# Will this change to a Trainium2 kernel pass its check?

The kernel runs 3 model parts in a row (gemma1b, dsv2, olmo1) on the 8 cores of one Trainium2 chip. It is written with Tile and Bass and kept as a source tree under src/, which a build step joins into one file. The check builds it, runs it in the instruction-level simulator with the race detector on, and compares the outputs with a reference. The source before the change passes.

## The change

~~~diff
--- a/src/common/consts.py
+++ b/src/common/consts.py
@@ -18,15 +18,17 @@
     "turn32": (CONST + 1024, [128, 128], BF16),
     "turn64": (CONST + 1280, [128, 128], BF16),
     "gain": (CONST + 1536, [128, ROWS], F32),
-    "mask1": (CONST + 1920, [128, 384], BF16),
-    "mask2": (CONST + 2688, [128, 2, 256], BF16),
-    "cos2": (CONST + 3712, [128, 256], BF16),
-    "sin2": (CONST + 4224, [128, 256], BF16),
-    "pos": (CONST + 4736, [128, 4], F32),
+    "mask1": (CONST + 1920, [128, 2, 384], BF16),
+    "mask2": (CONST + 3456, [128, 2, 256], BF16),
+    "cos2": (CONST + 4480, [128, 256], BF16),
+    "sin2": (CONST + 4992, [128, 256], BF16),
+    "pos": (CONST + 5504, [128, 6], F32),
     "eps": (CONST + 7424, [128, 4], F32),
     "ones32": (CONST + 7456, [128, 1], F32),
-    "cos1": (CONST + 4768, [128, 48], BF16),
-    "sin1": (CONST + 4864, [128, 48], BF16),
+    "cos1": (CONST + 5536, [128, 48], BF16),
+    "sin1": (CONST + 5632, [128, 48], BF16),
+    "cosq": (CONST + 5728, [128, 192], BF16),
+    "sinq": (CONST + 6112, [128, 192], BF16),
     "y0t": (CONST + 6528, [128, 9, 48], BF16),
 }
 EPS = [1152 * 1e-6, 256 * 1e-6, 2048 * 1e-6, 512 * 1e-6]
--- a/src/common/setup.py
+++ b/src/common/setup.py
@@ -8,8 +8,9 @@
 TEMPS = {
     "grow": (AT, [128, 128], BF16),
     "key1": (AT + 256, [128, 8, 48], I32),
-    "late": (AT + 1792, [128, 384], F32),
+    "late": (AT + 8448, [128, 2, 384], F32),
     "own": (AT + 3328, [128, 2, 128], BF16),
+    "query": (AT + 7424, [128, 2, 2, 128], BF16),
     "turns": (AT + 3840, [128, 256], F32),
     "grow2": (AT + 4864, [128, 128], BF16),
     "key2": (AT + 5120, [128, 8, 32], I32),
@@ -30,7 +31,9 @@
     for i, name in enumerate(("cos", "sin")):
         mine = ins["gemma1b_" + name].rearrange("(j c) d -> c j d", c=8)[bass.ds(pid, 1), :, :]
         nc.sync.dma_start(t.own[:48, i, :], mine.rearrange("o j d -> (o j) d"))
-    nc.sync.dma_start(c.pos[:, 2:4], t.where[:, bass.ds(pid * 2 + 2, 2)])
+        tiles = ins["gemma1b_" + name].rearrange("(s k p) d -> s p k d", s=2, p=96)
+        nc.sync.dma_start(t.query[:96, i, :, :], tiles[bass.ds(pid % 2, 1), :, :, :].rearrange("o p k d -> (o p) k d"))
+    nc.sync.dma_start(c.pos[:, 2:6], t.where[:, bass.ds(pid * 4 + 2, 4)])
 def load_rest(nc, ins, c, t):
     nc.gpsimd.iota(t.key1[:], [[1, 8], [8, 48]], base=0, channel_multiplier=0)
     nc.gpsimd.dma_start(t.turns[:], t.tables[:, 128:384])
@@ -52,7 +55,7 @@
             dve.up(nc.vector.tensor_scalar(c.gain[:, at : at + count], got[:, at - first : at - first + count], added, factor, ALU.add, ALU.mult))
 def fill_first(nc, lanes, arena, c, t):
     b = arena.banks
-    uses = [c.eps, c.ident, c.ones, c.ident32, c.gain, c.cos1, c.sin1, t.grow, t.own, b[0], b[2]]
+    uses = [c.eps, c.ident, c.ones, c.ident32, c.gain, c.cos1, c.sin1, c.cosq, c.sinq, t.grow, t.own, t.query, b[0], b[2]]
     with lanes.section("setup", uses) as s:
         pe, act, dve = s.pe, s.act, s.dve
         nc.vector.memset(c.ones[:], 1.0)
@@ -63,21 +66,27 @@
         rows = pe.up(nc.tensor.transpose(half(b[0])[:, 0:LATER], t.grow[:LATER, :], c.ident[:LATER, :LATER]))
         for i in range(2):
             last = nc.tensor.transpose(half(b[2])[:, 64 * i : 64 * i + 48], t.own[:48, i, :], c.ident[:48, :48])
+            for k in range(2):
+                at = 128 + 192 * i + 96 * k
+                last = nc.tensor.transpose(half(b[2])[:, at : at + 96], t.query[:96, i, k, :], c.ident[:96, :96])
         own = pe.up(last)
         nc.scalar.wait_ge(pe.sem, own)
         nc.scalar.copy(c.cos1[:], half(b[2])[:, 0:48])
-        act.up(nc.scalar.copy(c.sin1[:], half(b[2])[:, 64:112]))
+        nc.scalar.copy(c.sin1[:], half(b[2])[:, 64:112])
+        nc.scalar.copy(c.cosq[:], half(b[2])[:, 128:320])
+        act.up(nc.scalar.copy(c.sinq[:], half(b[2])[:, 320:512]))
         nc.vector.wait_ge(pe.sem, rows)
         gains(nc, dve, c, half(b[0]), 0, LATER)
 def mask(nc, lanes, c, t):
     with lanes.section("setup.mask", [c.mask1, c.pos, t.key1, t.late]) as s:
         dve = s.dve
         key = t.key1[:].rearrange("p c j -> p (c j)")
-        late = dve.up(nc.vector.tensor_scalar(t.late[:], key, c.pos[:, 2:3], None, ALU.is_gt))
-        nc.vector.wait_ge(dve.sem, late)
-        out = dve.up(nc.vector.scalar_tensor_tensor(t.late[:], key, c.pos[:, 3:4], t.late[:], ALU.is_le, ALU.add))
-        nc.vector.wait_ge(dve.sem, out)
-        dve.up(nc.vector.tensor_scalar(c.mask1[:], t.late[:], FAR, None, ALU.mult))
+        for g in range(2):
+            late = dve.up(nc.vector.tensor_scalar(t.late[:, g, :], key, c.pos[:, 2 + 2 * g : 3 + 2 * g], None, ALU.is_gt))
+            nc.vector.wait_ge(dve.sem, late)
+            out = dve.up(nc.vector.scalar_tensor_tensor(t.late[:, g, :], key, c.pos[:, 3 + 2 * g : 4 + 2 * g], t.late[:, g, :], ALU.is_le, ALU.add))
+            nc.vector.wait_ge(dve.sem, out)
+            dve.up(nc.vector.tensor_scalar(c.mask1[:, g, :], t.late[:, g, :], FAR, None, ALU.mult))
 def fill_rest(nc, lanes, arena, c, t):
     b = arena.banks
     uses = [c.ident, c.ones32, c.turn32, c.turn64, c.gain, c.mask2, c.cos2, c.sin2, c.pos, t.turns, t.grow2, t.key2, t.cs2, t.cs2r, b[1], b[3]]
--- a/src/common/tables.py
+++ b/src/common/tables.py
@@ -13,6 +13,8 @@
     p = np.arange(128)
     cols = [8 * (p % 32) + p // 32 + 4 * tile for tile in range(2)]
     for c in range(8):
-        cols += [8 * (p % 48) + c, 8 * (p % 48) + c - 256]
+        for g in range(2):
+            at = 192 * (c % 2) + 8 * (p % 24) + 4 * g + p // 24
+            cols += [at, at - 256]
     return np.stack(cols, axis=1).astype(np.float32)
 
--- a/src/gemma1b/attn_out.py
+++ b/src/gemma1b/attn_out.py
@@ -1,17 +1,25 @@
 from src.common.consts import ALU, GELU, gain
 from src.common import norms
-from src.gemma1b.config import OWN, TILES
+from src.gemma1b.config import HEADS, OWN, TILES, TURN
 def run(env, m):
     nc, lanes, c, b = env.nc, env.lanes, env.c, env.banks
-    uses = [m.sq, m.xg, m.rs, m.t, m.xt, m.x1, m.h2, c.ones, c.gain, c.eps, b[6], b[7], b[5]]
+    uses = [m.ysums, c.ident, m.sq, m.xg, m.rs, m.t, m.xt, m.x1, m.h2, c.ones, c.gain, c.eps, b[6], b[7], b[5]]
     with lanes.section("gemma.attn_out", uses) as s:
         pe, act, dve = s.pe, s.act, s.dve
-        y = b[6][:, : OWN * TILES].rearrange("p (n t) -> p n t", n=TILES)
-        sq = act.up(norms.squares(nc, m.sq[:], y))
+        for i in range(2):
+            for h in range(HEADS):
+                at = TURN * TILES * i
+                last = nc.tensor.matmul(b[6][:, at : at + TURN * TILES], c.ident[:, :], m.ysums[:, 2 * h + i, :, :], start=h == 0, stop=h == HEADS - 1)
+        full = pe.up(last)
+        y = b[6][:, : OWN * TILES].rearrange("p (s n t) -> p n s t", s=2, n=TILES)
+        halves = lambda ap: ap.rearrange("p n (s t) -> p n s t", s=2)
+        nc.scalar.wait_ge(pe.sem, full)
+        sq = act.up(norms.squares(nc, halves(m.sq[:]), y))
         nc.tensor.wait_ge(act.sem, sq)
         total = pe.up(norms.total(nc, c.ones, b[7][:, :OWN], lambda k: m.sq[:, k, :], TILES))
         nc.vector.wait_ge(act.sem, sq)
-        yg = dve.up(nc.vector.tensor_tensor(m.xg[:], y, norms.over_tokens(gain(c, "gemma1b_g_a2"), OWN), ALU.mult))
+        gains = gain(c, "gemma1b_g_a2").unsqueeze(2).unsqueeze(3).to_broadcast([128, TILES, 2, TURN])
+        yg = dve.up(nc.vector.tensor_tensor(halves(m.xg[:]), y, gains, ALU.mult))
         root = norms.root(nc, s, m.rs[:], b[7][:, :OWN], c.eps[:, 0:1], (pe, total))
         nc.vector.wait_ge(act.sem, root)
         nc.vector.wait_ge(dve.sem, yg)
--- a/src/gemma1b/config.py
+++ b/src/gemma1b/config.py
@@ -4,5 +4,6 @@
 FIRST = 32
 HIDDEN = 864
 HIDDEN_TILES = [(m * 128, min(128, HIDDEN - m * 128)) for m in range(7)]
-EPS = 1e-6
+TURN = 24
+QUERIES = 8 * TURN
 
--- a/src/gemma1b/entry.py
+++ b/src/gemma1b/entry.py
@@ -2,12 +2,12 @@
 from src.common import norms
 from src.common.arena import half
 from src.common.consts import ALU, gain
-from src.gemma1b.config import OWN, TILES
+from src.gemma1b.config import OWN, TILES, TURN
 def load(nc, ins, m, pid):
     nc.sync.dma_start(m.xo[:OWN, :], ins["gemma1b_x"].rearrange("(j c) d -> c j d", c=8)[bass.ds(pid, 1), :, :].rearrange("o j d -> (o j) d"))
 def run(env, m):
     nc, lanes, c, b = env.nc, env.lanes, env.c, env.banks
-    with lanes.section("gemma.entry", [m.xo, m.xt, m.sq, m.xg, m.rs, m.ho, c.ident, c.ones, c.gain, c.eps, b[6], b[7]]) as s:
+    with lanes.section("gemma.entry", [m.xo, m.xt, m.sq, m.xg, m.rs, m.hmine, c.ident, c.ones, c.gain, c.eps, b[6], b[7]]) as s:
         pe, act, dve = s.pe, s.act, s.dve
         for k in range(TILES):
             last = nc.tensor.transpose(half(b[6])[:, 48 * k : 48 * k + 48], m.xo[:OWN, 128 * k : 128 * k + 128], c.ident[:OWN, :OWN])
@@ -23,5 +23,10 @@
         root = norms.root(nc, s, m.rs[:], b[7][:, :OWN], c.eps[:, 0:1], (pe, total))
         nc.vector.wait_ge(act.sem, root)
         nc.vector.wait_ge(dve.sem, xg)
-        dve.up(nc.vector.tensor_tensor(m.ho[:], m.xg[:], norms.over_tiles(m.rs[:], TILES), ALU.mult))
+        halves = lambda ap: ap.rearrange("p n (s t) -> p s n t", s=2)
+        for i in range(2):
+            got = dve.up(nc.vector.tensor_tensor(m.hmine[:, i, :, :], halves(m.xg[:])[:, i, :, :], norms.over_tiles(m.rs[:, TURN * i : TURN * i + TURN], TILES), ALU.mult))
+        nc.vector.wait_ge(dve.sem, got)
+        copies = m.hmine[:, 0:2, :, :].rearrange("p s n t -> p (s n t)").unsqueeze(1).to_broadcast([128, 3, 432])
+        dve.up(nc.vector.tensor_copy(m.hmine[:, 2:8, :, :].rearrange("p (r s) n t -> p r (s n t)", r=3), copies))
 
--- a/src/gemma1b/keys.py
+++ b/src/gemma1b/keys.py
@@ -3,17 +3,17 @@
 from src.gemma1b.config import OWN, TILES
 def run(env, m):
     nc, lanes, c, b = env.nc, env.lanes, env.c, env.banks
-    uses = [m.ho, m.wk, m.wv, m.kprod, m.ksq, m.krs, m.kvo, c.ones, c.gain, c.eps, c.cos1, c.sin1, *b[:4]]
+    uses = [m.hmine, m.wk, m.wv, m.kprod, m.ksq, m.krs, m.kvo, c.ones, c.gain, c.eps, c.cos1, c.sin1, *b[:4]]
     with lanes.section("gemma.keys", uses) as s:
         pe, act, dve = s.pe, s.act, s.dve
         ready = []
         for part in range(2):
             for k in range(TILES):
-                last = nc.tensor.matmul(b[part][:, :OWN], m.wk[:, k, 128 * part : 128 * part + 128], m.ho[:, k, :], start=k == 0, stop=k == TILES - 1)
+                last = nc.tensor.matmul(b[part][:, :OWN], m.wk[:, k, 128 * part : 128 * part + 128], m.hmine[:, 0:2, k, :], start=k == 0, stop=k == TILES - 1)
             ready.append(pe.up(last))
         for part in range(2):
             for k in range(TILES):
-                last = nc.tensor.matmul(b[2][:, OWN * part : OWN * part + OWN], m.wv[:, k, 128 * part : 128 * part + 128], m.ho[:, k, :], start=k == 0, stop=k == TILES - 1)
+                last = nc.tensor.matmul(b[2][:, OWN * part : OWN * part + OWN], m.wv[:, k, 128 * part : 128 * part + 128], m.hmine[:, 0:2, k, :], start=k == 0, stop=k == TILES - 1)
         values = pe.up(last)
         lo, hi = b[0][:, :OWN], b[1][:, :OWN]
         prod = lambda i: m.kprod[:, i, :]
--- a/src/gemma1b/layer.py
+++ b/src/gemma1b/layer.py
@@ -1,17 +1,14 @@
-from src.common.stream import columns
 from src.gemma1b.config import HIDDEN_TILES
 def rows(env, name):
     return env.ins["gemma1b_" + name].rearrange("(k p) n -> p k n", p=128)
 def attention_loads(env, m):
-    wq = rows(env, "w_q")
-    singles = [(m.wk, rows(env, "w_k")), (m.wv, rows(env, "w_v")), (m.wq0, wq[:, :, 0:512]), (m.wq1, wq[:, :, 512:1024]), (m.wo, rows(env, "w_o"))]
-    return [[load] for load in singles]
+    return [[(w, rows(env, name))] for w, name in ((m.wk, "w_k"), (m.wv, "w_v"), (m.wq, "w_q"), (m.wo, "w_o"))]
 def lift_loads(env, m):
-    return [columns(m.gate, rows(env, "w_gate"), 3), columns(m.up, rows(env, "w_up"), 3)]
+    return [[(m.gate, rows(env, "w_gate"))], [(m.up, rows(env, "w_up"))]]
 def lower_loads(env, m):
     down = env.ins["gemma1b_w_down"]
     full = len(HIDDEN_TILES) - 1
     tail = HIDDEN_TILES[-1][1]
     body = down[: 128 * full, :].rearrange("(k p) n -> p k n", p=128)
-    return [[*columns(m.down, body, 4, m.down[:, :full, :]), (m.down, down[128 * full :, :], m.down[:tail, full, :])]]
+    return [[(m.down, body, m.down[:, :full, :]), (m.down, down[128 * full :, :], m.down[:tail, full, :])]]
 
--- a/src/gemma1b/mix.py
+++ b/src/gemma1b/mix.py
@@ -1,23 +1,19 @@
-from src.gemma1b.config import HEADS, OWN, TILES
+from src.common import ffn
+from src.gemma1b.config import QUERIES as Q, TILES
 def run(env, m):
-    nc, lanes, c, b = env.nc, env.lanes, env.c, env.banks
-    uses = [m.v, m.pt, m.mix, m.wo, b[4], b[5], b[6]]
-    with lanes.section("gemma.mix", uses) as s:
-        pe, act, dve = s.pe, s.act, s.dve
+    nc, b = env.nc, env.banks
+    with env.lanes.section("gemma.mix", [m.v, m.pt, m.mix, m.wo, m.yhead, b[0], b[1], b[3], *b[4:8]]) as s:
+        ready = []
         for part in range(2):
             for i in range(3):
-                last = nc.tensor.matmul(b[4 + part][:, :192], m.v[:, i, 128 * part : 128 * part + 128], m.pt[:, i, :], start=i == 0, stop=i == 2)
-            pe.up(last)
-        mix = m.mix[:].rearrange("p (h part) t -> p part h t", part=2)
-        views = [b[4 + part][:, :192].rearrange("p (h t) -> p h t", h=HEADS) for part in range(2)]
-        nc.scalar.wait_ge(pe.sem, 1)
-        act.up(nc.scalar.copy(mix[:, 0, :, :], views[0]))
-        nc.vector.wait_ge(pe.sem, 2)
-        dve.up(nc.vector.tensor_copy(mix[:, 1, :, :], views[1]))
-        nc.tensor.wait_ge(act.sem, 1)
-        nc.tensor.wait_ge(dve.sem, 1)
-        for n in range(TILES):
-            for k in range(2 * HEADS):
-                last = nc.tensor.matmul(b[6][:, OWN * n : OWN * n + OWN], m.wo[:, k, 128 * n : 128 * n + 128], m.mix[:, k, :], start=k == 0, stop=k == 2 * HEADS - 1)
-        pe.up(last)
+                last = nc.tensor.matmul(b[part][:, :Q], m.v[:, i, 128 * part : 128 * part + 128], m.pt[:, i, :], start=i == 0, stop=i == 2)
+            full = s.pe.up(last)
+            nc.vector.wait_ge(s.pe.sem, full)
+            ready.append(s.dve.up(nc.vector.tensor_copy(m.mix[:, part, :], b[part][:, :Q])))
+        ffn.lower(
+            nc, s, b[3:8], range(TILES), 2,
+            lambda n, k: m.wo[:, k, 128 * n : 128 * n + 128],
+            lambda k: m.mix[:, k, :], ready,
+            lambda n: m.yhead[:, :, n, :], Q, lambda bank: bank.rearrange("p (c t) -> p c t", c=8),
+        )
 
--- a/src/gemma1b/plan.py
+++ b/src/gemma1b/plan.py
@@ -2,9 +2,8 @@
 TABLE = {
     "wk": (W, [128, 9, 256], BF16),
     "wv": (W + 4608, [128, 9, 256], BF16),
-    "wq0": (W + 9216, [128, 9, 512], BF16),
-    "wq1": (W + 18432, [128, 9, 512], BF16),
-    "wo": (W + 27648, [128, 8, 1152], BF16),
+    "wq": (W + 9216, [128, 9, 256], BF16),
+    "wo": (W + 13824, [128, 2, 1152], BF16),
     "gate": (W + 46080, [128, 9, 864], BF16),
     "up": (W + 61632, [128, 9, 864], BF16),
     "down": (W + 77184, [128, 7, 1152], BF16),
@@ -13,14 +12,15 @@
     "sq": (A + 4032, [128, 9, 48], BF16),
     "xg": (A + 4896, [128, 9, 48], F32),
     "rs": (A + 49600, [128, 48], F32),
-    "ho": (A + 6624, [128, 9, 48], BF16),
-    "kprod": (A + 7488, [128, 4, 48], F32),
-    "ksq": (A + 8256, [128, 2, 48], BF16),
-    "krs": (A + 8448, [128, 48], F32),
-    "kvo": (A + 8640, [128, 4, 48], BF16),
-    "kvall": (A + 9024, [128, 8, 4, 48], BF16),
-    "vt": (A + 12096, [128, 2, 384], BF16),
-    "v": (A + 13632, [128, 3, 256], BF16),
+    "kprod": (A + 6624, [128, 4, 48], F32),
+    "ksq": (A + 7392, [128, 2, 48], BF16),
+    "krs": (A + 7584, [128, 48], F32),
+    "kvo": (A + 7776, [128, 4, 48], BF16),
+    "kvall": (A + 8160, [128, 8, 4, 48], BF16),
+    "hmine": (A + 11232, [128, 8, 9, 24], BF16),
+    "hq": (A + 39712, [128, 8, 9, 24], BF16),
+    "vt": (A + 47008, [128, 2, 384], BF16),
+    "v": (A + 43168, [128, 3, 256], BF16),
     "qprod": (A + 15168, [128, 4, 192], F32),
     "qsq": (A + 18240, [128, 2, 192], BF16),
     "qrs": (A + 19008, [128, 192], F32),
@@ -30,7 +30,9 @@
     "pn": (A + 26688, [128, 2, 384], BF16),
     "pt": (A + 28224, [128, 3, 192], BF16),
     "st": (A + 29376, [128, 16], F32),
-    "mix": (A + 29440, [128, 8, 48], BF16),
+    "mix": (A + 29440, [128, 2, 192], BF16),
+    "yhead": (A + 15168, [128, 8, 9, 24], BF16),
+    "ysums": (A + 49792, [128, 8, 9, 24], BF16),
     "t": (A + 30208, [128, 9, 48], F32),
     "h2": (A + 31936, [128, 9, 48], BF16),
     "x1": (A + 45280, [128, 9, 48], F32),
--- a/src/gemma1b/queries.py
+++ b/src/gemma1b/queries.py
@@ -1,23 +1,20 @@
 from src.common.consts import gain
 from src.common import heads
-from src.gemma1b.config import HEADS, OWN, TILES
+from src.gemma1b.config import QUERIES as Q, TILES
 def run(env, m):
     nc, lanes, c, b = env.nc, env.lanes, env.c, env.banks
-    uses = [m.ho, m.wq0, m.wq1, m.qprod, m.qsq, m.qrs, m.qt, c.ones, c.gain, c.eps, c.cos1, c.sin1, b[5], b[6], b[7]]
+    uses = [m.hq, m.wq, m.qprod, m.qsq, m.qrs, m.qt, c.ones, c.gain, c.eps, c.cosq, c.sinq, b[5], b[6], b[7]]
     with lanes.section("gemma.queries", uses) as s:
         ready = []
         for part in range(2):
-            for h in range(HEADS):
-                w = (m.wq0, m.wq1)[h // 2]
-                at = 256 * (h % 2) + 128 * part
-                for k in range(TILES):
-                    last = nc.tensor.matmul(b[5 + part][:, OWN * h : OWN * h + OWN], w[:, k, at : at + 128], m.ho[:, k, :], start=k == 0, stop=k == TILES - 1)
+            for k in range(TILES):
+                last = nc.tensor.matmul(b[5 + part][:, :Q], m.wq[:, k, 128 * part : 128 * part + 128], m.hq[:, :, k, :], start=k == 0, stop=k == TILES - 1)
             ready.append(s.pe.up(last))
-        lo, hi = b[5][:, :192], b[6][:, :192]
-        view = lambda ap: ap.rearrange("p (h t) -> p h t", h=HEADS)
-        every = lambda ap: ap.unsqueeze(1).to_broadcast([128, HEADS, OWN])
+        lo, hi = b[5][:, :Q], b[6][:, :Q]
+        view = lambda ap: ap.rearrange("p (c t) -> p c t", c=8)
+        order = lambda ap: ap.rearrange("p (t c) -> p c t", c=8)
         counts = heads.squares(nc, s, m.qsq, lo, hi, ready)
-        turned = heads.turn(nc, s, view(lo), view(hi), gain(c, "gemma1b_g_qn"), every(c.cos1[:]), every(c.sin1[:]), lambda i: view(m.qprod[:, i, :]), counts)
-        total = heads.totals(nc, s, c.ones, b[7][:, :192], m.qsq, counts)
-        heads.finish(nc, s, m.qt, lambda i: m.qprod[:, i, :], m.qrs[:], b[7][:, :192], total, turned, c.eps[:, 1:2])
+        turned = heads.turn(nc, s, view(lo), view(hi), gain(c, "gemma1b_g_qn"), order(c.cosq[:]), order(c.sinq[:]), lambda i: view(m.qprod[:, i, :]), counts)
+        total = heads.totals(nc, s, c.ones, b[7][:, :Q], m.qsq, counts)
+        heads.finish(nc, s, m.qt, lambda i: m.qprod[:, i, :], m.qrs[:], b[7][:, :Q], total, turned, c.eps[:, 1:2])
 
--- a/src/gemma1b/scores.py
+++ b/src/gemma1b/scores.py
@@ -16,7 +16,7 @@
         done = []
         for g in range(2):
             st = m.st[:ROWS, 4 * g : 4 * g + 4]
-            done.append(softmax.rows(nc, s, b[g][:ROWS, :384], c.mask1[:ROWS, :], m.sm[:ROWS, g, :], m.p[:ROWS, g, :], m.pn[:ROWS, g, :], st, ready[g]))
+            done.append(softmax.rows(nc, s, b[g][:ROWS, :384], c.mask1[:ROWS, g, :], m.sm[:ROWS, g, :], m.p[:ROWS, g, :], m.pn[:ROWS, g, :], st, ready[g]))
         nc.tensor.wait_ge(dve.sem, packed)
         for i in range(3):
             for part in range(2):
--- a/src/main.py
+++ b/src/main.py
@@ -3,7 +3,9 @@
 ALL = ("core_a", "core_b", "hbm")
 def input_shard_spec():
     columns, rows = (None, ALL), (ALL, None)
+    heads = ("core_a", "core_b")
     return {
+        "gemma1b_w_q": (None, heads), "gemma1b_w_o": (heads, None),
         "gemma1b_w_gate": columns, "gemma1b_w_up": columns, "gemma1b_w_down": rows,
         "dsv2_w_q": columns, "dsv2_w_lift": columns, "dsv2_w_o": rows,
         "dsv2_w_gate": columns, "dsv2_w_up": columns, "dsv2_w_down": rows,
--- a/src/schedule.py
+++ b/src/schedule.py
@@ -73,15 +73,17 @@
     nc.scalar.preload_act_table_set(LOG_EXP)
     setup.fill_first(nc, env.lanes, env.arena, env.c, t)
     g_entry.run(env, g)
-    with Round(tc, [g.kvall[:], g.hall[:]]) as r:
+    with Round(tc, [g.hq[:], g.kvall[:], g.ysums[:], g.hall[:]]) as r:
+        r.scatter(0, g.hmine[:])
         g_keys.run(env, g)
-        r.gather(0, g.kvo[:])
+        r.gather(1, g.kvo[:])
         g_queries.run(env, g)
         setup.mask(nc, env.lanes, env.c, t)
         g_scores.run(env, g)
         g_mix.run(env, g)
+        r.scatter(2, g.yhead[:])
         g_attn_out.run(env, g)
-        r.gather(1, g.h2[:])
+        r.gather(3, g.h2[:])
         setup.fill_rest(nc, env.lanes, env.arena, env.c, t)
 def dsv2_attention(env, d, g):
     nc, tc = env.nc, env.tc
~~~

## Review

The diff moves tiles in src/gemma1b/plan.py, among them v and vt, and adds hmine, hq, yhead and ysums, while the hunks leave several entries unprinted. Which offsets do the unprinted entries hold, and which tiles share bytes with the moved ones?

~~~text
$ cat -n src/gemma1b/plan.py | sed -n '1,60p'
1	from src.common.arena import BF16, F32, WEIGHT as W, WORK as A
2	TABLE = {
3	    "wk": (W, [128, 9, 256], BF16),
4	    "wv": (W + 4608, [128, 9, 256], BF16),
5	    "wq0": (W + 9216, [128, 9, 512], BF16),
6	    "wq1": (W + 18432, [128, 9, 512], BF16),
7	    "wo": (W + 27648, [128, 8, 1152], BF16),
8	    "gate": (W + 46080, [128, 9, 864], BF16),
9	    "up": (W + 61632, [128, 9, 864], BF16),
10	    "down": (W + 77184, [128, 7, 1152], BF16),
11	    "xo": (A, [128, 1152], BF16),
12	    "xt": (A + 2304, [128, 9, 48], F32),
13	    "sq": (A + 4032, [128, 9, 48], BF16),
14	    "xg": (A + 4896, [128, 9, 48], F32),
15	    "rs": (A + 49600, [128, 48], F32),
16	    "ho": (A + 6624, [128, 9, 48], BF16),
17	    "kprod": (A + 7488, [128, 4, 48], F32),
18	    "ksq": (A + 8256, [128, 2, 48], BF16),
19	    "krs": (A + 8448, [128, 48], F32),
20	    "kvo": (A + 8640, [128, 4, 48], BF16),
21	    "kvall": (A + 9024, [128, 8, 4, 48], BF16),
22	    "vt": (A + 12096, [128, 2, 384], BF16),
23	    "v": (A + 13632, [128, 3, 256], BF16),
24	    "qprod": (A + 15168, [128, 4, 192], F32),
25	    "qsq": (A + 18240, [128, 2, 192], BF16),
26	    "qrs": (A + 19008, [128, 192], F32),
27	    "qt": (A + 19776, [128, 2, 192], BF16),
28	    "sm": (A + 20544, [128, 2, 384], F32),
29	    "p": (A + 23616, [128, 2, 384], F32),
30	    "pn": (A + 26688, [128, 2, 384], BF16),
31	    "pt": (A + 28224, [128, 3, 192], BF16),
32	    "st": (A + 29376, [128, 16], F32),
33	    "mix": (A + 29440, [128, 8, 48], BF16),
34	    "t": (A + 30208, [128, 9, 48], F32),
35	    "h2": (A + 31936, [128, 9, 48], BF16),
36	    "x1": (A + 45280, [128, 9, 48], F32),
37	    "hall": (A + 32800, [128, 8, 9, 48], BF16),
38	    "act": (A, [128, 3, 256], F32),
39	    "hida": (A + 3072, [128, 7, 256], BF16),
40	    "hidb": (A + 39712, [128, 7, 128], BF16),
41	    "parta": (A + 6912, [128, 8, 9, 32], BF16),
42	    "partb": (A + 41504, [128, 8, 9, 16], BF16),
43	    "sumsa": (A + 20544, [128, 8, 9, 32], BF16),
44	    "sumsb": (A + 49792, [128, 8, 9, 16], BF16),
45	    "fold": (A + 11520, [128, 9, 32], F32),
46	    "fsq": (A + 12672, [128, 9, 32], BF16),
47	    "nat": (A + 47008, [128, 1152], BF16),
48	}
~~~

Lines 2-47 give xg 4896-6624, x1 45280-47008, rs 49600-49792 and sumsb from 49792. The new hq ends at 39712+3456=43168, where v begins, and ysums ends at 49792+3456=53248. What are WORK, CONST, AT, the setup temporaries and their limits?

~~~text
$ grep -rnE 'WORK|CONST\b|WEIGHT|AT \+|^AT|LIMIT|SIZE|def |class ' src/common
src/common/arena.py:4:CONST, WORK, WEIGHT, END = 0, 8192, 62272, 212800
src/common/arena.py:5:class Arena:
src/common/arena.py:6:    def __init__(self, nc, stack):
src/common/arena.py:12:    def lay(self, prefix, table):
src/common/arena.py:21:def half(bank):
src/common/stream.py:1:class Stream:
src/common/stream.py:3:    def __init__(self, tc):
src/common/stream.py:6:    def batch(self, *loads):
src/common/stream.py:13:    def run(self, batches):
src/common/stream.py:16:def columns(tensor, source, count, dst=None):
src/common/tables.py:2:def identity():
src/common/tables.py:4:def quarter_turn(half):
src/common/tables.py:12:def positions():
src/common/order.py:2:class Line:
src/common/order.py:3:    def __init__(self, sem):
src/common/order.py:5:    def up(self, ins):
src/common/order.py:9:class Section:
src/common/order.py:10:    def __init__(self, tc, name, sems, uses):
src/common/order.py:14:    def __enter__(self):
src/common/order.py:19:    def free(self, line, count, *tensors):
src/common/order.py:22:    def __exit__(self, *exc):
src/common/order.py:29:class Lanes:
src/common/order.py:31:    def __init__(self, tc):
src/common/order.py:34:    def section(self, name, uses):
src/common/setup.py:3:from src.common.arena import BF16, F32, WEIGHT, half
src/common/setup.py:7:AT = WEIGHT + 136320
src/common/setup.py:10:    "key1": (AT + 256, [128, 8, 48], I32),
src/common/setup.py:11:    "late": (AT + 1792, [128, 384], F32),
src/common/setup.py:12:    "own": (AT + 3328, [128, 2, 128], BF16),
src/common/setup.py:13:    "turns": (AT + 3840, [128, 256], F32),
src/common/setup.py:14:    "grow2": (AT + 4864, [128, 128], BF16),
src/common/setup.py:15:    "key2": (AT + 5120, [128, 8, 32], I32),
src/common/setup.py:16:    "cs2": (AT + 6144, [128, 2, 2, 32], BF16),
src/common/setup.py:17:    "cs2r": (AT + 6400, [128, 2, 2, 4, 32], BF16),
src/common/setup.py:19:def place(nc, arena):
src/common/setup.py:24:def load_first(nc, ins, c, t):
src/common/setup.py:29:def load_own(nc, ins, c, t, pid):
src/common/setup.py:34:def load_rest(nc, ins, c, t):
src/common/setup.py:49:def gains(nc, dve, c, got, first, last):
src/common/setup.py:53:def fill_first(nc, lanes, arena, c, t):
(86 lines in all)
~~~

Arena lines put WORK at 8192 and WEIGHT at 62272, so ysums ends at 61440, inside. AT is 198592; query ends at AT+8448 and late at AT+11520=210112, below 212800. How does setup.py, changed by the diff, load positions and its temporaries?

~~~text
$ cat -n src/common/setup.py | sed -n '8,86p'
8	TEMPS = {
9	    "grow": (AT, [128, 128], BF16),
10	    "key1": (AT + 256, [128, 8, 48], I32),
11	    "late": (AT + 1792, [128, 384], F32),
12	    "own": (AT + 3328, [128, 2, 128], BF16),
13	    "turns": (AT + 3840, [128, 256], F32),
14	    "grow2": (AT + 4864, [128, 128], BF16),
15	    "key2": (AT + 5120, [128, 8, 32], I32),
16	    "cs2": (AT + 6144, [128, 2, 2, 32], BF16),
17	    "cs2r": (AT + 6400, [128, 2, 2, 4, 32], BF16),
18	}
19	def place(nc, arena):
20	    t = arena.lay("setup", TEMPS)
21	    t.tables = nc.inline_tensor(np.concatenate([tables.identity(), tables.quarter_turn(32), tables.quarter_turn(64)], axis=1), "tables32")
22	    t.where = nc.inline_tensor(tables.positions(), "positions32")
23	    return t
24	def load_first(nc, ins, c, t):
25	    nc.scalar.dma_start(c.ident32[:], t.tables[:, 0:128])
26	    for name, (first, rows, _, _) in GAINS.items():
27	        if first < LATER:
28	            nc.scalar.dma_start(t.grow[first : first + rows, :], ins[name].rearrange("(r d) -> r d", d=128))
29	def load_own(nc, ins, c, t, pid):
30	    for i, name in enumerate(("cos", "sin")):
31	        mine = ins["gemma1b_" + name].rearrange("(j c) d -> c j d", c=8)[bass.ds(pid, 1), :, :]
32	        nc.sync.dma_start(t.own[:48, i, :], mine.rearrange("o j d -> (o j) d"))
33	    nc.sync.dma_start(c.pos[:, 2:4], t.where[:, bass.ds(pid * 2 + 2, 2)])
34	def load_rest(nc, ins, c, t):
35	    nc.gpsimd.iota(t.key1[:], [[1, 8], [8, 48]], base=0, channel_multiplier=0)
36	    nc.gpsimd.dma_start(t.turns[:], t.tables[:, 128:384])
37	    nc.gpsimd.dma_start(c.pos[:, 0:2], t.where[:, 0:2])
38	    for name, (first, rows, _, _) in GAINS.items():
39	        if first >= LATER:
40	            at = first - LATER
41	            nc.gpsimd.dma_start(t.grow2[at : at + rows, :], ins[name].rearrange("(r d) -> r d", d=128))
42	    for row, name in ((92, "olmo1_cos"), (93, "olmo1_sin")):
43	        for at in (0, 64):
44	            nc.gpsimd.dma_start(t.grow2[row - LATER : row - LATER + 1, at : at + 64], ins[name][:, :])
45	    for i, name in enumerate(("cos", "sin")):
46	        tiles = ins["dsv2_" + name].rearrange("(j q c) d -> c j q d", q=2, c=4)
47	        for k in range(4):
48	            nc.gpsimd.dma_start(t.cs2[32 * k : 32 * k + 32, i, :, :], tiles[k, :, :, :])
49	def gains(nc, dve, c, got, first, last):
50	    for at, count, added, factor in [*GAINS.values(), (92, 2, 0.0, 1.0)]:
51	        if first <= at < last:
52	            dve.up(nc.vector.tensor_scalar(c.gain[:, at : at + count], got[:, at - first : at - first + count], added, factor, ALU.add, ALU.mult))
53	def fill_first(nc, lanes, arena, c, t):
54	    b = arena.banks
55	    uses = [c.eps, c.ident, c.ones, c.ident32, c.gain, c.cos1, c.sin1, t.grow, t.own, b[0], b[2]]
56	    with lanes.section("setup", uses) as s:
57	        pe, act, dve = s.pe, s.act, s.dve
58	        nc.vector.memset(c.ones[:], 1.0)
59	        for i, value in enumerate(EPS):
60	            nc.vector.memset(c.eps[:, i : i + 1], value)
61	        ident = dve.up(nc.vector.tensor_copy(c.ident[:], c.ident32[:]))
62	        nc.tensor.wait_ge(dve.sem, ident)
63	        rows = pe.up(nc.tensor.transpose(half(b[0])[:, 0:LATER], t.grow[:LATER, :], c.ident[:LATER, :LATER]))
64	        for i in range(2):
65	            last = nc.tensor.transpose(half(b[2])[:, 64 * i : 64 * i + 48], t.own[:48, i, :], c.ident[:48, :48])
66	        own = pe.up(last)
67	        nc.scalar.wait_ge(pe.sem, own)
68	        nc.scalar.copy(c.cos1[:], half(b[2])[:, 0:48])
69	        act.up(nc.scalar.copy(c.sin1[:], half(b[2])[:, 64:112]))
70	        nc.vector.wait_ge(pe.sem, rows)
71	        gains(nc, dve, c, half(b[0]), 0, LATER)
72	def mask(nc, lanes, c, t):
73	    with lanes.section("setup.mask", [c.mask1, c.pos, t.key1, t.late]) as s:
74	        dve = s.dve
75	        key = t.key1[:].rearrange("p c j -> p (c j)")
76	        late = dve.up(nc.vector.tensor_scalar(t.late[:], key, c.pos[:, 2:3], None, ALU.is_gt))
77	        nc.vector.wait_ge(dve.sem, late)
78	        out = dve.up(nc.vector.scalar_tensor_tensor(t.late[:], key, c.pos[:, 3:4], t.late[:], ALU.is_le, ALU.add))
79	        nc.vector.wait_ge(dve.sem, out)
80	        dve.up(nc.vector.tensor_scalar(c.mask1[:], t.late[:], FAR, None, ALU.mult))
81	def fill_rest(nc, lanes, arena, c, t):
82	    b = arena.banks
83	    uses = [c.ident, c.ones32, c.turn32, c.turn64, c.gain, c.mask2, c.cos2, c.sin2, c.pos, t.turns, t.grow2, t.key2, t.cs2, t.cs2r, b[1], b[3]]
84	    with lanes.section("setup2", uses) as s:
85	        pe, act, dve, pool = s.pe, s.act, s.dve, s.pool
86	        keys = pool.up(nc.gpsimd.iota(t.key2[:], [[1, 8], [8, 32]], base=0, channel_multiplier=0))
~~~

The arena sizes hold for the diff's new tiles. The diff's Round in schedule.py gains two scatters. Which lines in src/common/exchange.py define gather, scatter, the permutation of cores and the slots?

~~~text
$ grep -rnE . src/common/exchange.py
1:from concourse import mybir
2:from concourse.libnrt import get_dma_mask_from_physical, logical_to_physical_core_id, PhysicalAddress
3:CHIP = [list(range(8))]
4:class Round:
5:    def __init__(self, tc, into):
6:        self.tc, self.into = tc, into
7:    def __enter__(self):
8:        self.ctx = self.tc.collective(replica_groups=CHIP, shared_outs=self.into, sems=len(self.into))
9:        self.cc = self.ctx.__enter__()
10:        return self
11:    def __exit__(self, *exc):
12:        return self.ctx.__exit__(*exc)
13:    def _send(self, i, mine, **how):
14:        count = self.cc.remote_dma_broadcast_einops(self.into[i], mine, remote_sem=self.cc.sems[i], **how)
15:        self.cc.wait_inc(self.cc.sems[i], count, acquire=[self.into[i]])
16:    def gather(self, i, mine, pattern="R p n t -> S p R n t"):
17:        self._send(i, mine, repeat=pattern)
18:    def scatter(self, i, mine, pattern="R p S n t -> S p R n t"):
19:        self._send(i, mine, rearrange=pattern)
20:def _route(arm, rank):
21:    phys = logical_to_physical_core_id(arm.logical - arm.logical % 8 + rank, arm.node_id_4)
22:    to = PhysicalAddress.from_phys(phys, node_id=arm.node_id_4)
23:    return to.pnc, to.rid, get_dma_mask_from_physical(int(arm) % 128, phys)
24:def to_rank0(tc, every, mine):
25:    nc = tc.nc
26:    nc.sync.dma_start(every[0], mine)
27:    with tc.collective(replica_groups=CHIP, shared_outs=[every[:]], sems=1, stream="rows") as cc:
28:        (arrived,) = cc.sems
29:        for arm in tc.SwitchCoreId(engines=[mybir.EngineType.Pool], n=128):
30:            rank = arm.logical % 8
31:            if rank:
32:                pid, rid, mask = _route(arm, 0)
33:                cc.remote_dma(every[rank], mine, remote_sem=arrived, pid=pid, routing_id=rid, dma_engine_mask=mask)
34:            else:
35:                cc.wait_entry_barrier(synchronizes=[every[:]])
36:                phys = [logical_to_physical_core_id(arm.logical + r, arm.node_id_4) for r in range(8)]
37:                total = sum(get_dma_mask_from_physical(p, phys[0]).bit_count() for p in phys[1:])
38:                cc.wait_inc(arrived, total, acquire=[every[:]])
39:def on_rank0(tc, body):
40:    for arm in tc.SwitchCoreId(engines=[mybir.EngineType.SP], n=128):
(42 lines in all)
~~~

exchange.py lines 13-19 show that scatter picks block S for rank S and that _send passes its arrival count to wait_inc with acquire; setup.py shows own and the per-core positions on nc.sync, and pos columns 0:2 on nc.gpsimd. The diff's uses lists now guard hmine, query and ysums. How does Section in src/common/order.py, named by the first grep, order tiles, and release them?

~~~text
$ cat -n src/common/order.py | sed -n '1,50p'
1	ENGINES = ("pe", "act", "dve", "pool")
2	class Line:
3	    def __init__(self, sem):
4	        self.sem, self.n = sem, 0
5	    def up(self, ins):
6	        ins.then_inc(self.sem, 1)
7	        self.n += 1
8	        return self.n
9	class Section:
10	    def __init__(self, tc, name, sems, uses):
11	        self.tc, self.name, self.uses, self.done = tc, name, list(uses), {}
12	        self.lines = {e: Line(sems[e]) for e in ENGINES}
13	        self.early = set()
14	    def __enter__(self):
15	        self.pe, self.act, self.dve, self.pool = (self.lines[e] for e in ENGINES)
16	        self.ctx = self.tc.tile_critical(name=self.name, done=self.done)
17	        self.ctx.__enter__()
18	        return self
19	    def free(self, line, count, *tensors):
20	        self.done.setdefault((line.sem, count), []).extend(t[:] for t in tensors)
21	        self.early |= {id(t) for t in tensors}
22	    def __exit__(self, *exc):
23	        if exc[0] is None:
24	            last = [t[:] for t in self.uses if id(t) not in self.early]
25	            for line in self.lines.values():
26	                if line.n:
27	                    self.done.setdefault((line.sem, line.n), []).extend(last)
28	        return self.ctx.__exit__(*exc)
29	class Lanes:
30	    RING = 4
31	    def __init__(self, tc):
32	        self.tc, self.turn = tc, 0
33	        self.sets = [{e: tc.alloc_semaphore(f"lane_{e}{i}") for e in ENGINES} for i in range(self.RING)]
34	    def section(self, name, uses):
35	        sems = self.sets[self.turn % self.RING]
36	        self.turn += 1
37	        return Section(self.tc, name, sems, uses)
~~~

The previous lines did not show what orders two tiles of the same bytes. schedule.py, changed by the diff, holds the order of loads, sections and rounds. Which work precedes and follows the Gemma round, and when are the weight batches and setup temporaries started?

~~~text
$ cat -n src/schedule.py | sed -n '30,109p'
30	import src.olmo1.scores as o_scores
31	import src.olmo1.token as o_token
32	from src.common import setup
33	from src.common.consts import GELU, LOG_EXP, SILU
34	from src.common.env import Env
35	from src.common.exchange import Round, on_rank0
36	def run(tc, ins, outs, stack):
37	    nc = tc.nc
38	    env = Env(tc, ins, stack)
39	    g = env.arena.lay("gemma", g_plan.TABLE)
40	    d = env.arena.lay("dsv2", d_plan.TABLE)
41	    o = env.arena.lay("olmo", o_plan.TABLE)
42	    t = setup.place(nc, env.arena)
43	    with tc.manual_schedule():
44	        gemma_attention(env, g, t)
45	        env.stream.run(g_layer.lower_loads(env, g))
46	        env.stream.run(d_layer.attention_loads(env, d))
47	        g_ffn.first(env, g)
48	        d_ffn.prepare(env, d)
49	        env.stream.run(d_layer.lift_loads(env, d))
50	        dsv2_attention(env, d, g)
51	        with Round(tc, [d.sums[:], d.hall2[:]]) as r:
52	            r.scatter(0, d.part[:])
53	            env.stream.run(o_layer.loads(env, o))
54	            g_fold.run(env, g, second=True)
55	            d_attn_out.run(env, d)
56	            r.gather(1, d.h[:])
57	            o_cache.run(env, o)
58	        store0 = g_output.run(env, g, outs[0])
59	        d_ffn.first(env, d)
60	        y1, store1 = tail(env, d, o, outs)
61	        o_output.clear(env, o)
62	        on_rank0(tc, lambda: (store0(), o_output.residual(env, o, y1), store1()))
63	        o_output.finish(env, o, outs[2])
64	def gemma_attention(env, g, t):
65	    nc, tc = env.nc, env.tc
66	    setup.load_first(nc, env.ins, env.c, t)
67	    setup.load_rest(nc, env.ins, env.c, t)
68	    pid = nc.sync.partition_id()
69	    g_entry.load(nc, env.ins, g, pid)
70	    setup.load_own(nc, env.ins, env.c, t, pid)
71	    env.stream.run(g_layer.attention_loads(env, g))
72	    env.stream.run(g_layer.lift_loads(env, g))
73	    nc.scalar.preload_act_table_set(LOG_EXP)
74	    setup.fill_first(nc, env.lanes, env.arena, env.c, t)
75	    g_entry.run(env, g)
76	    with Round(tc, [g.kvall[:], g.hall[:]]) as r:
77	        g_keys.run(env, g)
78	        r.gather(0, g.kvo[:])
79	        g_queries.run(env, g)
80	        setup.mask(nc, env.lanes, env.c, t)
81	        g_scores.run(env, g)
82	        g_mix.run(env, g)
83	        g_attn_out.run(env, g)
84	        r.gather(1, g.h2[:])
85	        setup.fill_rest(nc, env.lanes, env.arena, env.c, t)
86	def dsv2_attention(env, d, g):
87	    nc, tc = env.nc, env.tc
88	    with Round(tc, [g.sumsa[:], d.hall[:], d.latall[:], g.sumsb[:]]) as r:
89	        r.scatter(0, g.parta[:])
90	        d_layer.pack(env, d)
91	        nc.scalar.preload_act_table_set(GELU)
92	        g_ffn.lift_piece(env, g, 0, 4)
93	        nc.scalar.preload_act_table_set(LOG_EXP)
94	        g_fold.run(env, g, second=False)
95	        d_entry.run(env, d)
96	        r.gather(1, d.h[:])
97	        d_latent.run(env, d)
98	        r.gather(2, d.lat[:])
99	        nc.scalar.preload_act_table_set(GELU)
100	        g_ffn.lift_piece(env, g, 4, 7)
101	        nc.scalar.preload_act_table_set(LOG_EXP)
102	        g_ffn.lower_piece(env, g, 0, 9)
103	        r.scatter(3, g.partb[:])
104	        d_queries.run(env, d)
105	        d_ffn.prepare_lower(env, d)
106	        env.stream.run(d_layer.lower_loads(env, d))
107	        d_keys.run(env, d)
108	    d_scores.run(env, d)
109	    d_mix.run(env, d)
~~~

schedule.py shows mix between scores and attn_out, and order.py shows that a section releases its uses at the final counts, except tensors given to free(), which are released at the count named there. The diff's mix calls ffn.lower with banks 3-7, ready counts and Q=192 columns. Which waits, bank reuse and copies does ffn.lower in src/common/ffn.py make?

~~~text
$ cat -n src/common/ffn.py | sed -n '1,80p'
1	from src.common.consts import ALU
2	def lift(nc, s, banks, tiles, depth, gate, up, moving, act_fn, act, hidden, columns):
3	    pe, sc, dve = s.pe, s.act, s.dve
4	    ring, counts = len(banks), []
5	    for i, (m, rows) in enumerate(tiles):
6	        bank = banks[i % ring]
7	        if i >= ring:
8	            nc.tensor.wait_ge(dve.sem, counts[i - ring])
9	        for at, w in ((0, gate), (256, up)):
10	            for k in range(depth):
11	                last = nc.tensor.matmul(bank[: w(m, k).shape[-1], at : at + columns], w(m, k), moving(k), start=k == 0, stop=k == depth - 1)
12	        full = pe.up(last)
13	        nc.scalar.wait_ge(pe.sem, full)
14	        if i >= ring:
15	            nc.scalar.wait_ge(dve.sem, counts[i - ring])
16	        lit = sc.up(nc.scalar.activation(act(i % ring)[:rows, :columns], bank[:rows, :columns], act_fn))
17	        nc.vector.wait_ge(sc.sem, lit)
18	        counts.append(dve.up(nc.vector.tensor_tensor(hidden(m), act(i % ring)[:rows, :columns], bank[:rows, 256 : 256 + columns], ALU.mult)))
19	    return counts
20	def lower(nc, s, banks, outs, depth, down, hidden, ready, out, columns, view):
21	    pe, sc, dve = s.pe, s.act, s.dve
22	    ring, freed = len(banks), []
23	    for i, n in enumerate(outs):
24	        bank = banks[i % ring]
25	        if i >= ring:
26	            line, count = freed[i - ring]
27	            nc.tensor.wait_ge(line.sem, count)
28	        for k in range(depth):
29	            if i == 0 and ready:
30	                nc.tensor.wait_ge(dve.sem, ready[k])
31	            last = nc.tensor.matmul(bank[:, :columns], down(n, k), hidden(k), start=k == 0, stop=k == depth - 1)
32	        full = pe.up(last)
33	        if i % 2:
34	            nc.vector.wait_ge(pe.sem, full)
35	            freed.append((dve, dve.up(nc.vector.tensor_copy(out(n), view(bank[:, :columns])))))
36	        else:
37	            nc.scalar.wait_ge(pe.sem, full)
38	            freed.append((sc, sc.up(nc.scalar.copy(out(n), view(bank[:, :columns])))))
39	def fold(nc, pe, ident, bank, parts, columns):
40	    for r in range(8):
41	        last = nc.tensor.matmul(bank[:, :columns], ident[:, :], parts(r), start=r == 0, stop=r == 7)
42	    return pe.up(last)
~~~

ffn.py lines 20-38 use only waits returned by up: part 0 and 1 copies precede their matmuls, and banks are reused after the copy count. The diff touches scores.py. Which scores.py uses, waits, banks and tiles v, vt, pt and p order the new mask, v placement and row grouping?

~~~text
$ cat -n src/gemma1b/scores.py | sed -n '1,50p'
1	from src.common.arena import half
2	from src.common import softmax
3	from src.gemma1b.config import OWN
4	ROWS = 2 * OWN
5	def run(env, m):
6	    nc, lanes, c, b = env.nc, env.lanes, env.c, env.banks
7	    uses = [m.qt, m.kvall, m.vt, m.v, m.sm, m.p, m.pn, m.pt, m.st, c.mask1, c.ident, *b[:5]]
8	    with lanes.section("gemma.scores", uses) as s:
9	        pe, act, dve = s.pe, s.act, s.dve
10	        ready = []
11	        for g in range(2):
12	            for part in range(2):
13	                last = nc.tensor.matmul(b[g][:ROWS, :384], m.qt[:, part, ROWS * g : ROWS * g + ROWS], m.kvall[:, :, part, :], start=part == 0, stop=part == 1)
14	            ready.append(pe.up(last))
15	        packed = dve.up(nc.vector.tensor_copy(m.vt[:].rearrange("p n (c t) -> p c n t", c=8), m.kvall[:, :, 2:4, :]))
16	        done = []
17	        for g in range(2):
18	            st = m.st[:ROWS, 4 * g : 4 * g + 4]
19	            done.append(softmax.rows(nc, s, b[g][:ROWS, :384], c.mask1[:ROWS, :], m.sm[:ROWS, g, :], m.p[:ROWS, g, :], m.pn[:ROWS, g, :], st, ready[g]))
20	        nc.tensor.wait_ge(dve.sem, packed)
21	        for i in range(3):
22	            for part in range(2):
23	                last = nc.tensor.transpose(half(b[4])[:, 256 * i + 128 * part : 256 * i + 128 * part + 128], m.vt[:, part, 128 * i : 128 * i + 128], c.ident[:, :])
24	        values = pe.up(last)
25	        nc.scalar.wait_ge(pe.sem, values)
26	        act.up(nc.scalar.copy(m.v[:].rearrange("p i e -> p (i e)"), half(b[4])[:, :768]))
27	        for g in range(2):
28	            nc.tensor.wait_ge(dve.sem, done[g])
29	            for i in range(3):
30	                last = nc.tensor.transpose(half(b[2 + g])[:, ROWS * i : ROWS * i + ROWS], m.pn[:ROWS, g, 128 * i : 128 * i + 128], c.ident[:ROWS, :ROWS])
31	            flipped = pe.up(last)
32	            dst, src = m.pt[:, :, ROWS * g : ROWS * g + ROWS], half(b[2 + g])[:, 0 : 3 * ROWS].rearrange("p (i q) -> p i q", i=3)
33	            if g:
34	                nc.vector.wait_ge(pe.sem, flipped)
35	                dve.up(nc.vector.tensor_copy(dst, src))
36	            else:
37	                nc.scalar.wait_ge(pe.sem, flipped)
38	                act.up(nc.scalar.copy(dst, src))
~~~

scores.py lines 13-38 wait on returned counts and use the key order c, t, which agrees with mask1; rows 96g match g in the position table. The diff's queries.py calls heads.squares, turn, totals and finish. Do their shapes and waits accept 8x24 columns and the strided cosq?

~~~text
$ cat -n src/common/heads.py | sed -n '1,60p'
1	from src.common.consts import ACT, ALU
2	from src.common.norms import root
3	def squares(nc, s, sq, lo, hi, ready):
4	    counts = []
5	    for i, bank in enumerate((lo, hi)):
6	        nc.scalar.wait_ge(s.pe.sem, ready[i])
7	        counts.append(s.act.up(nc.scalar.activation(sq[:, i, :], bank, ACT.Square)))
8	    return counts
9	def totals(nc, s, ones, bank, sq, counts):
10	    for i in range(2):
11	        nc.tensor.wait_ge(s.act.sem, counts[i])
12	        last = nc.tensor.matmul(bank, ones[:, :], sq[:, i, :], start=i == 0, stop=i == 1)
13	    return s.pe.up(last)
14	def turn(nc, s, lo, hi, gains, cos, sin, prod, counts):
15	    dve = s.dve
16	    nc.vector.wait_ge(s.act.sem, counts[0])
17	    dve.up(nc.vector.scalar_tensor_tensor(prod(0), lo, gains[:, 0:1], cos, ALU.mult, ALU.mult))
18	    dve.up(nc.vector.scalar_tensor_tensor(prod(1), lo, gains[:, 0:1], sin, ALU.mult, ALU.mult))
19	    nc.vector.wait_ge(s.act.sem, counts[1])
20	    first = dve.up(nc.vector.scalar_tensor_tensor(prod(2), hi, gains[:, 1:2], sin, ALU.mult, ALU.mult))
21	    second = dve.up(nc.vector.scalar_tensor_tensor(prod(3), hi, gains[:, 1:2], cos, ALU.mult, ALU.mult))
22	    nc.vector.wait_ge(dve.sem, first)
23	    dve.up(nc.vector.tensor_tensor(prod(0), prod(0), prod(2), ALU.subtract))
24	    nc.vector.wait_ge(dve.sem, second)
25	    return dve.up(nc.vector.tensor_tensor(prod(1), prod(1), prod(3), ALU.add))
26	def finish(nc, s, out, prod, rs, bank, total_count, last, eps):
27	    dve = s.dve
28	    nc.vector.wait_ge(s.act.sem, root(nc, s, rs, bank, eps, (s.pe, total_count)))
29	    nc.vector.wait_ge(dve.sem, last)
30	    for i in range(2):
31	        count = dve.up(nc.vector.tensor_tensor(out[:, i, :], prod(i), rs, ALU.mult))
32	    return count
~~~

heads.py lines 3-32 use returned counts and take AP views, so 8x24 is accepted there. The diff drops columns from layer.py, removes EPS, ho, wq0 and wq1, and alters batches. Who still names them, and how does Stream use its semaphores?

~~~text
$ grep -rnE '\.ho\b|\.wq[01]\b|config import .*EPS|\bOWN \*|pid % |c\.mask1|c\.pos\b|hbm|stream\b|wait_ge\(self|self\.(sems?|turn|tc)\b|tensor, source|def batch|for .* in batches|enumerate\(loads|enumerate\(batch' src
src/main.py:3:ALL = ("core_a", "core_b", "hbm")
src/gemma1b/mix.py:21:                last = nc.tensor.matmul(b[6][:, OWN * n : OWN * n + OWN], m.wo[:, k, 128 * n : 128 * n + 128], m.mix[:, k, :], start=k == 0, stop=k == 2 * HEADS - 1)
src/gemma1b/queries.py:6:    uses = [m.ho, m.wq0, m.wq1, m.qprod, m.qsq, m.qrs, m.qt, c.ones, c.gain, c.eps, c.cos1, c.sin1, b[5], b[6], b[7]]
src/gemma1b/queries.py:11:                w = (m.wq0, m.wq1)[h // 2]
src/gemma1b/queries.py:14:                    last = nc.tensor.matmul(b[5 + part][:, OWN * h : OWN * h + OWN], w[:, k, at : at + 128], m.ho[:, k, :], start=k == 0, stop=k == TILES - 1)
src/gemma1b/layer.py:1:from src.common.stream import columns
src/gemma1b/layer.py:7:    singles = [(m.wk, rows(env, "w_k")), (m.wv, rows(env, "w_v")), (m.wq0, wq[:, :, 0:512]), (m.wq1, wq[:, :, 512:1024]), (m.wo, rows(env, "w_o"))]
src/gemma1b/scores.py:7:    uses = [m.qt, m.kvall, m.vt, m.v, m.sm, m.p, m.pn, m.pt, m.st, c.mask1, c.ident, *b[:5]]
src/gemma1b/scores.py:19:            done.append(softmax.rows(nc, s, b[g][:ROWS, :384], c.mask1[:ROWS, :], m.sm[:ROWS, g, :], m.p[:ROWS, g, :], m.pn[:ROWS, g, :], st, ready[g]))
src/gemma1b/attn_out.py:9:        y = b[6][:, : OWN * TILES].rearrange("p (n t) -> p n t", n=TILES)
src/gemma1b/entry.py:10:    with lanes.section("gemma.entry", [m.xo, m.xt, m.sq, m.xg, m.rs, m.ho, c.ident, c.ones, c.gain, c.eps, b[6], b[7]]) as s:
src/gemma1b/entry.py:26:        dve.up(nc.vector.tensor_tensor(m.ho[:], m.xg[:], norms.over_tiles(m.rs[:], TILES), ALU.mult))
src/gemma1b/keys.py:6:    uses = [m.ho, m.wk, m.wv, m.kprod, m.ksq, m.krs, m.kvo, c.ones, c.gain, c.eps, c.cos1, c.sin1, *b[:4]]
src/gemma1b/keys.py:12:                last = nc.tensor.matmul(b[part][:, :OWN], m.wk[:, k, 128 * part : 128 * part + 128], m.ho[:, k, :], start=k == 0, stop=k == TILES - 1)
src/gemma1b/keys.py:16:                last = nc.tensor.matmul(b[2][:, OWN * part : OWN * part + OWN], m.wv[:, k, 128 * part : 128 * part + 128], m.ho[:, k, :], start=k == 0, stop=k == TILES - 1)
src/schedule.py:45:        env.stream.run(g_layer.lower_loads(env, g))
src/schedule.py:46:        env.stream.run(d_layer.attention_loads(env, d))
src/schedule.py:49:        env.stream.run(d_layer.lift_loads(env, d))
src/schedule.py:53:            env.stream.run(o_layer.loads(env, o))
src/schedule.py:71:    env.stream.run(g_layer.attention_loads(env, g))
src/schedule.py:72:    env.stream.run(g_layer.lift_loads(env, g))
src/schedule.py:106:        env.stream.run(d_layer.lower_loads(env, d))
src/common/stream.py:4:        self.tc, self.turn = tc, 0
src/common/stream.py:5:        self.sems = [tc.alloc_semaphore(f"stream{i}") for i in range(self.DEPTH)]
src/common/stream.py:6:    def batch(self, *loads):
src/common/stream.py:7:        sem = self.sems[self.turn % self.DEPTH]
src/common/stream.py:9:        with self.tc.tile_critical(name=f"load{self.turn}", done={(sem, 16 * len(loads)): [t[:] for t in tensors]}):
src/common/stream.py:10:            for tensor, source, *dst in loads:
src/common/stream.py:11:                self.tc.nc.sync.dma_start(dst[0] if dst else tensor[:], source).then_inc(sem, 16)
src/common/stream.py:12:        self.turn += 1
src/common/stream.py:14:        for loads in batches:
src/common/stream.py:16:def columns(tensor, source, count, dst=None):
src/common/stream.py:19:    return [(tensor, source[:, :, at : at + step], dst[:, :, at : at + step]) for at in range(0, source.shape[2], step)]
src/common/order.py:4:        self.sem, self.n = sem, 0
src/common/order.py:6:        ins.then_inc(self.sem, 1)
src/common/order.py:11:        self.tc, self.name, self.uses, self.done = tc, name, list(uses), {}
src/common/order.py:16:        self.ctx = self.tc.tile_critical(name=self.name, done=self.done)
src/common/order.py:32:        self.tc, self.turn = tc, 0
src/common/order.py:35:        sems = self.sets[self.turn % self.RING]
src/common/order.py:36:        self.turn += 1
(57 lines in all)
~~~

The matches for ho, wq0 and wq1 are in files the diff edits, but 17 lines were cut, so the list is incomplete; stream.py lines 7-11 scale its count by batch length. The diff's attn_out adds one pe increment. Do the unprinted lines use literal counts or touch banks 6 and 7 unguarded?

~~~text
$ cat -n src/gemma1b/attn_out.py | sed -n '1,50p'
1	from src.common.consts import ALU, GELU, gain
2	from src.common import norms
3	from src.gemma1b.config import OWN, TILES
4	def run(env, m):
5	    nc, lanes, c, b = env.nc, env.lanes, env.c, env.banks
6	    uses = [m.sq, m.xg, m.rs, m.t, m.xt, m.x1, m.h2, c.ones, c.gain, c.eps, b[6], b[7], b[5]]
7	    with lanes.section("gemma.attn_out", uses) as s:
8	        pe, act, dve = s.pe, s.act, s.dve
9	        y = b[6][:, : OWN * TILES].rearrange("p (n t) -> p n t", n=TILES)
10	        sq = act.up(norms.squares(nc, m.sq[:], y))
11	        nc.tensor.wait_ge(act.sem, sq)
12	        total = pe.up(norms.total(nc, c.ones, b[7][:, :OWN], lambda k: m.sq[:, k, :], TILES))
13	        nc.vector.wait_ge(act.sem, sq)
14	        yg = dve.up(nc.vector.tensor_tensor(m.xg[:], y, norms.over_tokens(gain(c, "gemma1b_g_a2"), OWN), ALU.mult))
15	        root = norms.root(nc, s, m.rs[:], b[7][:, :OWN], c.eps[:, 0:1], (pe, total))
16	        nc.vector.wait_ge(act.sem, root)
17	        nc.vector.wait_ge(dve.sem, yg)
18	        t = dve.up(nc.vector.tensor_tensor(m.t[:], m.xg[:], norms.over_tiles(m.rs[:], TILES), ALU.mult))
19	        nc.vector.wait_ge(dve.sem, t)
20	        x1 = dve.up(nc.vector.tensor_tensor(m.x1[:], m.xt[:], m.t[:], ALU.add))
21	        nc.scalar.wait_ge(dve.sem, x1)
22	        sq = act.up(norms.squares(nc, m.sq[:], m.x1[:]))
23	        nc.vector.wait_ge(dve.sem, x1)
24	        xg = dve.up(nc.vector.tensor_tensor(m.xg[:], m.x1[:], norms.over_tokens(gain(c, "gemma1b_g_m"), OWN), ALU.mult))
25	        nc.tensor.wait_ge(act.sem, sq)
26	        total = pe.up(norms.total(nc, c.ones, b[5][:, :OWN], lambda k: m.sq[:, k, :], TILES))
27	        root = norms.root(nc, s, m.rs[:], b[5][:, :OWN], c.eps[:, 0:1], (pe, total))
28	        nc.scalar.preload_act_table_set(GELU)
29	        nc.vector.wait_ge(act.sem, root)
30	        nc.vector.wait_ge(dve.sem, xg)
31	        dve.up(nc.vector.tensor_tensor(m.h2[:], m.xg[:], norms.over_tiles(m.rs[:], TILES), ALU.mult))
~~~

attn_out.py lines 12-31 wait on returned counts, so one further increment shifts no literal. The new Round in the diff has four semaphores and scatters hmine and yhead through remote_dma_broadcast_einops. How does the library order the send after its source, release it, and barrier shared_outs?

~~~text
$ grep -rnE 'def (collective|remote_dma|wait_inc|wait_entry|_entry|_barrier)|entry_barrier|shared_outs|len\(.*sems|synchronizes=' lib/concourse
(library or docs, not printed)
~~~

The last matches name barrier and acquire code in quad_alltoall.py and collective declarations, but they did not show how a send waits for or releases its source, so that point stays open. Uses, counts and offsets read earlier hold. The question for this check is whether the changed kernel passes with 8 cores.

## Verdict

1. The change gives each core one head for half the tokens: hmine is scattered to hq, head outputs yhead are scattered to ysums, and attn_out adds four heads.
2. Memory: hq ends at 39712+3456=43168, where v starts; v ends at 44704, before x1 at 45280. vt starts at 47008, where x1 ends, and stops at 48544. ysums starts at 49792, where rs ends, and stops at 53248 (61440 with WORK), below WEIGHT 62272. late ends at AT+11520=210112, below 212800.
3. Waits: mix, attn_out, heads.py and ffn.py wait on counts returned by up. The new pe increment shifts no literal; ffn.lower waits for a bank's copy before it uses that bank again. Sections name the new tiles in uses, which Section releases at final counts.
4. Arrivals: exchange.py lines 13-15 acquire hq and ysums before queries and attn_out. Their bytes meet no gemma tile live in this round.
5. Order: receiver c holds tokens 192(c%2)+8t+R. Positions, cosq order and the mask pairs at column 4c+2 agree; ysums blocks 2h+i give half i.
6. Open: library handling of send sources and barriers, reuse by dsv2 tiles, the core-to-shard mapping and bf16 rounding were not read. The weightiest is the release of hmine and yhead before parta and later tiles reuse them; the existing gather and scatter use the same _send path, so it likely holds.

Forecast: passes.

## The check

~~~text
tile_stack_gemma1b_dsv2_olmo1.py: 49 modules, 1451 lines
Relative error of output 0 in the simulator: 5.047e-03
Relative error of output 1 in the simulator: 6.667e-03
Relative error of output 2 in the simulator: 7.557e-03
1 passed
~~~

## What the pass rests on

The check passed with relative errors up to 7.557e-03. The buffer choice to examine is ysums at A+49792, apart from sm and p, which are in use while remote yhead blocks may arrive. How does the library text describe shared_outs?

~~~text
$ grep -rnE 'shared_outs|shared outs' lib/concourse/tile.py
(library or docs, not printed)
~~~

Whether two tiles of one address are linked depends on how they are laid. src/common/arena.py, named by the first grep, defines lay. Does lay give each entry its own tensor at a fixed offset, without a claim on shared bytes?

~~~text
$ cat -n src/common/arena.py | sed -n '1,24p'
1	from types import SimpleNamespace
2	from concourse import mybir
3	BF16, F32 = mybir.dt.bfloat16, mybir.dt.float32
4	CONST, WORK, WEIGHT, END = 0, 8192, 62272, 212800
5	class Arena:
6	    def __init__(self, nc, stack):
7	        self.nc = nc
8	        self.base = -(-nc.sbuf_base // 64) * 64
9	        self.slab = stack.enter_context(nc.sbuf_tensor("arena", [128, END // 4], F32, align_bytes=64))
10	        assert nc.sbuf_base - self.base >= END, (nc.sbuf_base, self.base)
11	        self.banks = [stack.enter_context(nc.psum_tensor(f"bank{i}", [128, 512], F32)) for i in range(8)]
12	    def lay(self, prefix, table):
13	        out = {}
14	        for name, (at, shape, dtype) in table.items():
15	            size = 2 if dtype == BF16 else 4
16	            for n in shape[1:]:
17	                size *= n
18	            assert at % 32 == 0 and at + size <= END, (prefix, name, at, size)
19	            out[name] = self.nc.alloc_sbuf_tensor_at(f"{prefix}_{name}", shape, dtype, offset=self.base + at)
20	        return SimpleNamespace(**out)
21	def half(bank):
22	    return bank[:, :].bitcast(BF16)
~~~

arena.py lines 14-19 place named tensors at fixed offsets without an overlap test; the collective method's matches for shared_outs in tile.py include lines 2329, 2342, 2429 and 2445. What does the text there say of the entry signal's place?

~~~text
$ cat -n lib/concourse/tile.py | sed -n '2336,2415p'
(library or docs, not printed)
~~~

The docstring at tile.py lines 2353-2355 puts the shared APs on the barrier's first step, which is then the only high-priority one. It excepts HBM pairs, where the two steps are both high-priority and the APs go with the second. This Round spans 8 cores, so the signal in question is the first step's. The question is what the check reports when ysums takes the bytes of sm and the first bytes of p, tiles which local scores still uses after that signal.

The offset A+49792 keeps ysums apart from tiles that gemma.scores uses after the Round's entry signal. At A+20544 ysums covers 20544-24000: all of sm (20544-23616) and the first 384 bytes of p (23616-24000). A peer's yhead scatter waits for this core's entry signal and its kvo, both issued before this core's softmax, so nothing orders the peer's write after the softmax accesses. The race detector should then report a RaceCondition between the remote write to ysums and a local access to sm or p.

~~~diff
--- a/src/gemma1b/plan.py
+++ b/src/gemma1b/plan.py
@@ -32,7 +32,7 @@
     "st": (A + 29376, [128, 16], F32),
     "mix": (A + 29440, [128, 2, 192], BF16),
     "yhead": (A + 15168, [128, 8, 9, 24], BF16),
-    "ysums": (A + 49792, [128, 8, 9, 24], BF16),
+    "ysums": (A + 20544, [128, 8, 9, 24], BF16),
     "t": (A + 30208, [128, 9, 48], F32),
     "h2": (A + 31936, [128, 9, 48], BF16),
     "x1": (A + 45280, [128, 9, 48], F32),
~~~

data race: the build likely succeeds, and the simulator should raise RaceCondition between a remote DMA write into gemma_ysums and a softmax access to gemma_sm or gemma_p on another core.

~~~text
tile_stack_gemma1b_dsv2_olmo1.py: 49 modules, 1451 lines
E   concourse.bass_interp.WorkerRaceCondition: Worker process crashed during simulation: 1 (exit code 1), 2 (exit code 1), 3 (exit code 1), 4 (exit code 1), 5 (exit code 1), 6 (exit code 1), 7 (exit code 1), 8 (exit code 1)
E   Worker 1 raised bass_rust.RaceCondition: Multi-core race on timed_kernel/gemma_ysums_144: prior op issued by core 0, current op issued by core 5 (detected on core 0)
E   WRITE(timed_kernel/gemma_ysums_144) without proper synchronization with prior op READ(timed_kernel/gemma_sm_137) which is core 0 Activation instruction #25, but this WRITE is only synchronized with core 0 Activation instructions through #19.
E   Prior Instruction I-535 : ACT Activation wait:S[lane_dve1]>=12 out=[dt.float32@timed_kernel/gemma_p_138_set+384:[[768, 96], [1, 384]], dt.float32@timed_kernel/gemma_st_141_set+6:[[16, 96], [1, 1]]] in=[dt.float32@timed_kernel/gemma_sm_137_set+384:[[768, 96], [1, 384]], dt.float32@timed_kernel/gemma_st_141_set+5:[[16, 96], [1, 1]], 1, 0] func=ActivationFunctionType.Exp  update:S[lane_act1]++1 layer=timed_kernel
E   Current Instruction I-621 :  PL RemoteDMABroadcastHostgenTriggerAnt wait:S[DMAHOSTGEN1_88]>=16 out=[dt.bfloat16@timed_kernel/gemma_ysums_144_set:[[1728, 128], [1, 1728]]] in=[dt.bfloat16@timed_kernel/gemma_yhead_143_set:[[1728, 128], [1, 1728]]] contiguous_bytes=432 remote_sem=127 remote_sem_name=collective_2_88 local_sem_update=SyncUpdate(sync_type='semaphore', id=153, ant_name='DMAHOSTGEN3_88', update_mode='sem-add-imm', update_value=16, update_reg=None) src_stride_d=432 src_stride_i=262144 src_stride_j=0 dst_stride_s=432 dst_stride_i=262144 dst_stride_j=0 dim_i=128 dim_j=1 dst_shared=False cce=0 cce_dtype=0 replica_group_size=8 port_peer_only=False  layer=timed_kernel
E   Prior READ AP: PhysicalAccessPattern(ap=[[768, 96], [1, 384]], offset=384, dtype=dt.float32, dynamic_ap_info=None, memref='timed_kernel/gemma_sm_137', memsetref='timed_kernel/gemma_sm_137_set', shape_register=None, bass_ap=None)
E   Current WRITE AP: PhysicalAccessPattern(ap=[[1728, 128], [1, 216]], offset=1080, dtype=dt.bfloat16, dynamic_ap_info=None, memref='timed_kernel/gemma_ysums_144', memsetref='timed_kernel/gemma_ysums_144_set', shape_register=None, bass_ap=None)
E   Shadow view of prior READ:309
E   Shadow view of current WRITE:379
E   Prior Instruction Traceback:
E     File "test_sim_stack_gemma1b_dsv2_olmo1.py", line 1161, in test_tile_stack_gemma1b_dsv2_olmo1
E       _rtest()
E     File "test_sim_stack_gemma1b_dsv2_olmo1.py", line 867, in test_tile_stack_gemma1b_dsv2_olmo1
E       _ret = tile_stack_gemma1b_dsv2_olmo1_kernel(tc, ins, outs)
E     File "src/main.py:17, in tile_stack_gemma1b_dsv2_olmo1_kernel
E       schedule__run(tc, {name: ap for name, ap in ins.items()}, outs, stack)
E     File "src/schedule.py:44, in schedule__run
E       schedule__gemma_attention(env, g, t)
E     File "src/schedule.py:82, in schedule__gemma_attention
E       gemma1b_scores__run(env, g)
E     File "src/gemma1b/scores.py:19, in gemma1b_scores__run
E       done.append(common_softmax__rows(nc, s, b[g][:gemma1b_scores__ROWS, :384], c.mask1[:gemma1b_scores__ROWS, g, :], m.sm[:gemma1b_scores__ROWS, g, :], m.p[:gemma1b_scores__ROWS, g, :], m.pn[:gemma1b_scores__ROWS, g, :], st, ready[g]))
E     File "src/common/softmax.py:10, in common_softmax__rows
E       got = act.up(nc.scalar.activation(p, masked, common_consts__ACT.Exp, bias=st[:, 1:2], scale=scale, accum_out=st[:, 2:3]))
E   Current Instruction Traceback:
E     File "test_sim_stack_gemma1b_dsv2_olmo1.py", line 1161, in test_tile_stack_gemma1b_dsv2_olmo1
E       _rtest()
E     File "test_sim_stack_gemma1b_dsv2_olmo1.py", line 867, in test_tile_stack_gemma1b_dsv2_olmo1
E       _ret = tile_stack_gemma1b_dsv2_olmo1_kernel(tc, ins, outs)
E     File "src/main.py:17, in tile_stack_gemma1b_dsv2_olmo1_kernel
E       schedule__run(tc, {name: ap for name, ap in ins.items()}, outs, stack)
E     File "src/schedule.py:44, in schedule__run
E       schedule__gemma_attention(env, g, t)
E     File "src/schedule.py:84, in schedule__gemma_attention
E       r.scatter(2, g.yhead[:])
E     File "src/common/exchange.py:19, in scatter
E       self._send(i, mine, rearrange=pattern)
E     File "src/common/exchange.py:14, in _send
E       count = self.cc.remote_dma_broadcast_einops(self.into[i], mine, remote_sem=self.cc.sems[i], **how)
E     File "concourse/tile.py", line 989, in remote_dma_broadcast_einops
E     File "concourse/bass.py", line 830, in remote_dma_broadcast_einops
E   (The other workers' errors are in this exception's `raised`, and on stderr.)
1 failed
~~~

## Why

In src/gemma1b/plan.py the changed kernel places ysums at A+49792, directly after rs and clear of sm and p, and that version passed. With the offset alone changed to A+20544, where sm begins, worker 1 reported a RaceCondition: core 5's scatter of yhead into ysums was not ordered after core 0's Activation read of sm at src/common/softmax.py:10. The write was synchronized with core 0's Activation instructions only through #19, and the read was #25. The try isolates the placement of ysums. The runs do not isolate hq, the release of hmine and yhead, or the semaphore counts. In the Gemma Round of these sources, receive buffers on bytes apart from the other tiles used locally inside that Round held, and ysums laid over sm and part of p failed.

Read before the verdict: src/gemma1b/plan.py:1-60, src/common/setup.py:8-86, src/common/order.py:1-50, src/schedule.py:30-109, src/common/ffn.py:1-80, src/gemma1b/scores.py:1-50, src/common/heads.py:1-60, src/gemma1b/attn_out.py:1-50.
